# Will this change to a Trainium2 kernel pass its check?

The kernel runs 3 model parts in a row (w2v, aftf, olmo1) on the 8 cores of one Trainium2 chip. It is written with Tile and Bass and kept as a source tree under src/, which a build step joins into one file. The check builds it, runs it in the instruction-level simulator with the race detector on, and compares the outputs with a reference. The source before the change passes.

## The change

~~~diff
--- a/src/common/project.py
+++ b/src/common/project.py
@@ -23,11 +23,14 @@
             ready = s.dve.tick(nc.vector.bn_stats(out=sc[:, 2 + 6 * half : 8 + 6 * half], in_=x[:, cols]))
         ready = norms.rstd(s, nc, sc, p.eps, a["power"][0:T, 0:1], norms.mean_var(s, nc, sc, ready))
         s.dve.wait(ready)
-        ready = s.dve.tick(norms.normalize(nc, z[0:T, :], x[:, :], sc))
-        s.pool.wait(ready)
-        s.pool.tick(nc.gpsimd.tensor_tensor(out=x[:, :], in0=x[:, :], in1=a[p.after][0:T, :], op=ALU.add))
-        s.last(s.dve, z, a.pair[0], a.pair[1])
-        s.last(s.pool, x, a[p.scratch], a["power"], a[p.after])
+        s.dve.tick(norms.normalize(nc, z[0:T, :], x[:, :], sc))
+        s.last(s.dve, x, z, a[p.scratch], a.pair[0], a.pair[1])
+        s.last(s.pool, a["power"])
+def bias(K, p):
+    x, after = K.A[p.x], K.A[p.after]
+    with section(K, "bias_" + p.x) as s:
+        s.pool.tick(K.nc.gpsimd.tensor_tensor(out=x[:, :], in0=x[:, :], in1=after[0 : p.T, :], op=ALU.add))
+        s.last(s.pool, x, after)
 def columns(K, p):
     nc, a, T = K.nc, K.A, p.T
     z, h, vec = a[p.z], a[p.h], a[p.vec]
--- a/src/schedule.py
+++ b/src/schedule.py
@@ -51,6 +51,7 @@
         project.norm(K, A)
         project.columns(K, A)
         gather(K, "hA_d", "hA_s")
+        project.bias(K, A)
         attend.steps(K, both, 4)
         tables.load(K, ACTF.Gelu_apprx_tanh)
         fold = olmo1_fold.Fold(K, 0)
@@ -74,6 +75,7 @@
         project.columns(K, B)
         x1()
         gather(K, "hB_d", "hB_s")
+        project.bias(K, B)
         tables.load(K, ACTF.Exp)
         near.flip(K)
         warm.run(K, 20)
@@ -86,6 +88,7 @@
         for p in (C, D):
             project.columns(K, p)
             gather(K, p.hd, p.h)
+        project.bias(K, P)
         mlp.run(K, B, (3,), (0, 1))
         fold = olmo1_fold.Fold(K, 1)
         olmo1_fold.steps(K, fold, 8)
~~~

## Review

The change moves the addition of the after tile out of project.norm into a new section named bias. The question here is how norm reads before the change, and which tiles it hands over at its end.

~~~text
$ cat -n src/common/project.py | sed -n '1,80p'
1	from src.common import norms
2	from src.common.section import section
3	from src.common.types import ACTF, ALU
4	def matmuls(K, p, loads=()):
5	    nc, a, T = K.nc, K.A, p.T
6	    mix, w = a[p.mix], a[p.w]
7	    with section(K, "project_" + p.x) as s:
8	        for half in range(2):
9	            for r in range(8):
10	                cols = slice(512 * half, 512 * half + 512)
11	                mm = nc.tensor.matmul(a.bank(2 * half)[0:T, :], lhsT=mix[:, r, :], rhs=w[:, r, cols], start=r == 0, stop=r == 7)
12	                if half == r == 0:
13	                    K.stream.put(K, s, loads, s.pe.tick(mm))
14	            s.free(s.pe.tick(mm), a.pair[half])
15	        s.last(s.pe, mix, w)
16	def norm(K, p):
17	    nc, a, T = K.nc, K.A, p.T
18	    x, z, sc = a[p.x], a[p.z], a[p.scratch][0:T, p.row, :]
19	    with section(K, "norm_" + p.x) as s:
20	        for half in range(2):
21	            ps, cols = a.bank(2 * half), slice(512 * half, 512 * half + 512)
22	            s.dve.wait(s.dve.tick(nc.vector.tensor_tensor(out=x[:, cols], in0=x[:, cols], in1=ps[0:T, :], op=ALU.add)))
23	            ready = s.dve.tick(nc.vector.bn_stats(out=sc[:, 2 + 6 * half : 8 + 6 * half], in_=x[:, cols]))
24	        ready = norms.rstd(s, nc, sc, p.eps, a["power"][0:T, 0:1], norms.mean_var(s, nc, sc, ready))
25	        s.dve.wait(ready)
26	        ready = s.dve.tick(norms.normalize(nc, z[0:T, :], x[:, :], sc))
27	        s.pool.wait(ready)
28	        s.pool.tick(nc.gpsimd.tensor_tensor(out=x[:, :], in0=x[:, :], in1=a[p.after][0:T, :], op=ALU.add))
29	        s.last(s.dve, z, a.pair[0], a.pair[1])
30	        s.last(s.pool, x, a[p.scratch], a["power"], a[p.after])
31	def columns(K, p):
32	    nc, a, T = K.nc, K.A, p.T
33	    z, h, vec = a[p.z], a[p.h], a[p.vec]
34	    with section(K, "columns_" + p.h) as s:
35	        for half, clock in enumerate((s.dve, s.act)):
36	            ps, chunks = a.half(p.banks[half]), (range(5), range(5, 8))[half]
37	            for i, k in enumerate(chunks):
38	                x = z[p.at : p.at + T, :].rearrange("p (f k) -> p f k", k=8)[:, :, k]
39	                step = nc.tensor.transpose(ps[:, T * i : T * i + T], x, a["ident"][p.at : p.at + T, p.at : p.at + T])
40	            clock.wait(s.pe.tick(step))
41	            for i, k in enumerate(chunks):
42	                g, b = vec[:, p.gain + k : p.gain + k + 1], vec[:, p.bias + k : p.bias + k + 1]
43	                out, in_ = h[:, k, :], ps[:, T * i : T * i + T]
44	                if half:
45	                    step = nc.scalar.activation(out=out, in_=in_, func=ACTF.Identity, bias=b, scale=g)
46	                else:
47	                    step = nc.vector.tensor_scalar(out=out, in0=in_, scalar1=g, scalar2=b, op0=ALU.mult, op1=ALU.add)
48	            clock.tick(step)
49	            s.last(clock, h, vec, a.pair[p.banks[half] // 2])
50	        s.last(s.pe, z, a["ident"])
~~~

The lines showed that norm hands over z and pair[0], pair[1] on the vector clock and x, scratch, power and after on the pool clock, at lines 29 and 30. The question is what section, tick, wait, last and free do.

~~~text
$ cat -n src/common/section.py | sed -n '1,80p'
1	from contextlib import contextmanager
2	ENGINES = ("tensor", "scalar", "vector", "gpsimd")
3	def whole(t):
4	    return t[tuple(slice(None) for _ in t.shape)]
5	class Clock:
6	    def __init__(self, section, engine, sem):
7	        self.section, self.engine, self.sem, self.n, self.seen = section, engine, sem, 0, {}
8	    def tick(self, step):
9	        step.then_inc(self.sem, 1)
10	        self.n += 1
11	        return self, self.n
12	    def wait(self, *marks):
13	        for clock, n in marks:
14	            if clock.section is self.section and self.seen.get(clock, 0) < n:
15	                self.seen[clock] = n
16	                self.engine.wait_ge(clock.sem, n)
17	class Section:
18	    def __init__(self, nc, sems, done):
19	        self.done, self.at_end, self.loads = done, {}, {}
20	        self.sp = Clock(self, nc.sync, None)
21	        self.clocks = [Clock(self, getattr(nc, e), sem) for e, sem in zip(ENGINES, sems)]
22	        self.pe, self.act, self.dve, self.pool = self.clocks
23	    def free(self, mark, *tensors):
24	        self.done.setdefault((mark[0].sem, mark[1]), []).extend(map(whole, tensors))
25	    def last(self, clock, *tensors):
26	        for t in tensors:
27	            self.at_end[clock, t.name] = t
28	    def close(self):
29	        for (clock, _), t in self.at_end.items():
30	            self.free((clock, clock.n), t)
31	        for c in self.clocks:
32	            if c.n:
33	                self.done.setdefault((c.sem, c.n), [])
34	@contextmanager
35	def section(K, name):
36	    done = {}
37	    with K.nc.named_scope(name), K.tc.tile_critical(name=name, done=done):
38	        s = Section(K.nc, K.sems, done)
39	        yield s
40	        s.close()
~~~

The diff hands power over on the pool clock though norm no longer issues the addition there. The question is which engines norms.rstd, norms.mean_var and norms.normalize use, and which of them touch scratch and power.

~~~text
$ cat -n src/common/norms.py | sed -n '1,60p'
1	from src.common.types import ALU
2	def stats(s, nc, x, sc):
3	    nc.vector.bn_stats(out=sc[:, 2:8], in_=x[:, 0:512])
4	    return s.dve.tick(nc.vector.bn_stats(out=sc[:, 8:14], in_=x[:, 512:1024]))
5	def mean_var(s, nc, sc, *ready):
6	    s.dve.wait(*ready)
7	    return s.dve.tick(nc.vector.bn_aggr(out=sc[:, 0:2], in_=sc[:, 2:14].rearrange("p (a b) -> p a b", a=2)))
8	def rstd(s, nc, sc, eps, power, ready):
9	    v = sc[:, :, 1] if len(sc.shape) == 3 else sc[:, 1:2]
10	    s.pool.wait(ready)
11	    s.pool.wait(s.pool.tick(nc.gpsimd.tensor_scalar(out=v, in0=v, scalar1=float(eps), scalar2=None, op0=ALU.add)))
12	    return s.pool.tick(nc.gpsimd.tensor_tensor(out=v, in0=v, in1=power, op=ALU.pow))
13	def shift(s, nc, sc, ready):
14	    s.pool.wait(ready)
15	    return s.pool.tick(nc.gpsimd.tensor_scalar(out=sc[:, 14:15], in0=sc[:, 0:1], scalar1=sc[:, 1:2], scalar2=-1.0, op0=ALU.mult, op1=ALU.mult))
16	def normalize(nc, z, x, sc):
17	    return nc.vector.tensor_scalar(out=z, in0=x, scalar1=sc[:, 0:1], scalar2=sc[:, 1:2], op0=ALU.subtract, op1=ALU.mult)
~~~

The lines showed that section.py signals completion per clock semaphore and count through done, and that norms.rstd uses power on gpsimd with two pool ticks, while mean_var and normalize run on vector. The question is the order of the schedule and which sections lie between norm and the new bias.

~~~text
$ cat -n src/schedule.py | sed -n '1,80p'
1	from src.aftf import enter, mix, near
2	from src.aftf import groups as aftf_groups
3	from src.aftf import load as aftf_load
4	from src.aftf import plan as aftf_plan
5	from src.common import arena, consts, exchange, finish, mlp, project, stores, tables, warm
6	from src.common.context import Kernel
7	from src.common.types import ACTF
8	from src.olmo1 import down, gateup
9	from src.olmo1 import enter as olmo1_enter
10	from src.olmo1 import fold as olmo1_fold
11	from src.olmo1 import load as olmo1_load
12	from src.olmo1 import plan as olmo1_plan
13	from src.w2v import attend, load, qkv
14	from src.w2v import enter as w2v_enter
15	from src.w2v import config as w2v
16	from src.w2v import plan as w2v_plan
17	from src.w2v.groups import GROUP
18	PLAN = {**consts.PLAN, **w2v_plan.PLAN, **aftf_plan.PLAN, **olmo1_plan.PLAN}
19	def run(tc, ins, outs):
20	    nc = tc.nc
21	    with nc.sbuf_tensor("arena", [128, arena.SIZE // 4], arena.F32) as slab:
22	        K = Kernel(tc, ins, outs, arena.Arena(nc, slab, PLAN))
23	        with tc.manual_schedule():
24	            stages(K)
25	def stages(K):
26	    a, load_ = K.A, K.stream.issue
27	    A, B, (C, D), P = GROUP["A"], GROUP["B"], aftf_groups.STRIPES, aftf_groups.PROJECT
28	    load_(K, "first", load.first(K))
29	    K.read_rank()
30	    load.norm_vectors(K)
31	    consts.make(K)
32	    load_(K, "heads", load.entered(K) + load.heads(K) + aftf_load.positions(K) + load.kept(K))
33	    load.other_vectors(K)
34	    with exchange.round_of(K, 6, "h0_1", "mixA_d", "mixB_d", "hA_d", "pA_d0", "pA_d1"):
35	        load.cast(K, 0, 16)
36	        w2v_enter.run(K)
37	        gather(K, "h0_1", "h0_s")
38	        load.biases(K)
39	        load.cast(K, 16, 39)
40	        near.weigh(K)
41	        qkv.run(K, 0, load.second(K) + olmo1_load.vectors(K) + olmo1_load.gate_up(K, "up00", "up01"))
42	        load.residual(K)
43	        qkv.run(K, 1, olmo1_load.gate_up(K, "gate00"))
44	        load_(K, "olmo1_0", olmo1_load.gate_up(K, "gate01") + aftf_load.vectors(K))
45	        both = attend.Attend(K, (w2v.A, w2v.B))
46	        attend.steps(K, both, 12)
47	        scatter(K, "mixA_d", "mixA_s")
48	        olmo1_load.cast(K)
49	        attend.steps(K, both, 4)
50	        project.matmuls(K, A)
51	        project.norm(K, A)
52	        project.columns(K, A)
53	        gather(K, "hA_d", "hA_s")
54	        attend.steps(K, both, 4)
55	        tables.load(K, ACTF.Gelu_apprx_tanh)
56	        fold = olmo1_fold.Fold(K, 0)
57	        olmo1_fold.steps(K, fold)
58	        mlp.run(K, A, range(4), loads=aftf_load.early(K))
59	        mlp.run(K, A, downs=range(4))
60	        scatter(K, "pA_d0", "pA_s0")
61	        mlp.run(K, A, downs=range(4, 8))
62	        pA = scatter(K, "pA_d1", "pA_s1", later=True)
63	        attend.steps(K, both, 5)
64	        pA()
65	        scatter(K, "mixB_d", "mixB_s")
66	        aftf_load.cast(K)
67	    with exchange.round_of(K, 5, "x1_d", "hB_d", "mix2_d", "h2_d0", "h2_d1"):
68	        finish.run(K, A, ("stg2", 0), olmo1_load.gate_up(K, "up11"))
69	        enter.run(K, a["yA"])
70	        project.matmuls(K, B)
71	        project.columns(K, aftf_groups.ENTER)
72	        x1 = gather(K, "x1_d", "x1_s", later=True)
73	        project.norm(K, B)
74	        project.columns(K, B)
75	        x1()
76	        gather(K, "hB_d", "hB_s")
77	        tables.load(K, ACTF.Exp)
78	        near.flip(K)
79	        warm.run(K, 20)
80	        mix.run(K, aftf_load.late(K))
~~~

The schedule lines showed norm for A at 51, for B at 73. The question is where the after tiles, the x names and the scratch and power tiles are named over the whole source.

~~~text
$ grep -rnE 'after|scratch|"power"|\bp\.x\b' src
src/olmo1/enter.py:9:        s.dve.wait(norms.rstd(s, nc, sc, EPS, a["power"][0:32, 0:1], ready))
src/olmo1/enter.py:12:        s.last(s.pool, a["power"])
src/common/tables.py:4:        s.act.tick(K.nc.scalar.activation(out=K.A["warm"][:, :], in_=K.A["power"][:, :], func=func))
src/common/tables.py:5:        s.last(s.act, K.A["warm"], K.A["power"])
src/common/project.py:7:    with section(K, "project_" + p.x) as s:
src/common/project.py:18:    x, z, sc = a[p.x], a[p.z], a[p.scratch][0:T, p.row, :]
src/common/project.py:19:    with section(K, "norm_" + p.x) as s:
src/common/project.py:24:        ready = norms.rstd(s, nc, sc, p.eps, a["power"][0:T, 0:1], norms.mean_var(s, nc, sc, ready))
src/common/project.py:28:        s.pool.tick(nc.gpsimd.tensor_tensor(out=x[:, :], in0=x[:, :], in1=a[p.after][0:T, :], op=ALU.add))
src/common/project.py:30:        s.last(s.pool, x, a[p.scratch], a["power"], a[p.after])
src/common/consts.py:5:    "power": (203 * KB + 256, (128, 8), F32, 0, 17),
src/common/consts.py:11:    K.nc.gpsimd.memset(K.A["power"][:, :], -0.5)
src/common/consts.py:12:    K.nc.scalar.copy(K.A["warm"][:, :], K.A["power"][:, :])
src/common/finish.py:5:    x, y, rows = a[p.x], a[p.y], slice(p.at, p.at + T)
src/aftf/groups.py:4:PROJECT = SimpleNamespace(T=MINE, mix="mix2_d", w="wo2", x="xC", z="zg2", scratch="stg2", row=1, eps=EPS, after="bd2")
src/aftf/enter.py:10:        s.dve.wait(norms.rstd(s, nc, sc, EPS, a["power"][0:64, 0:1], ready))
src/aftf/enter.py:14:        s.last(s.pool, x, a["xC"], a["bo2"], a["power"])
src/w2v/groups.py:7:        T=g.mine, mix=f"mix{n}_d", w="wo1", x="x" + n, z="zg", h=f"h{n}_s", scratch="stg1", row="AB".index(n), vec="vec1", gain=GM, bias=BM, eps=EPS,
src/w2v/groups.py:8:        after="bd1", banks=banks, hd=f"h{n}_d", wup="wup1", hid="hid" + n, bup=BUP, wdn="wdn1", ps=f"p{n}_s", pd=f"p{n}_d", y="y" + n, at=0,
src/w2v/enter.py:19:        ready = norms.rstd(s, nc, sc, EPS, a["power"][0:ROWS, 0:1], norms.mean_var(s, nc, sc, rows))
src/w2v/enter.py:29:        s.last(s.pool, st, a["power"])
src/w2v/enter.py:38:    ready = norms.rstd(s, nc, st[:, t0:t1, :], EPS, K.A["power"][:, 0 : t1 - t0], ready)
~~~

The grep showed x as xA, xB and xC, after as bd1 and bd2, scratch as stg1 and stg2. The question is how the arena places tiles and what limits their lifetimes.

~~~text
$ cat -n src/common/arena.py | sed -n '1,80p'
1	from src.common.types import BF16, F32
2	SIZE = 207 * 1024
3	PAIRS = 4
4	def width(shape, dtype):
5	    n = 4 if dtype == F32 else 2
6	    for d in shape[1:]:
7	        n *= d
8	    return n
9	def check(plan):
10	    rows = [(o, o + width(s, t), a, b, n) for n, (o, s, t, a, b) in plan.items()]
11	    for i, (lo, hi, a, b, n) in enumerate(rows):
12	        assert hi <= SIZE and lo % 32 == 0, f"{n} ends at {hi}"
13	        for lo2, hi2, a2, b2, n2 in rows[:i]:
14	            assert hi <= lo2 or hi2 <= lo or b < a2 or b2 < a, f"{n} and {n2} share bytes in stages {max(a, a2)}..{min(b, b2)}"
15	class Arena:
16	    def __init__(self, nc, slab, plan):
17	        check(plan)
18	        base = nc.lookup_mloc(slab).addr
19	        self.t = {n: nc.alloc_sbuf_tensor_at(n, list(s), t, offset=base + o) for n, (o, s, t, _, _) in plan.items()}
20	        for name, shape in (("y0_root", [1280, 1024]), ("y1_root0", [256, 1024]), ("y1_root1", [256, 1024]), ("y2_root0", [256, 1536]), ("y2_root1", [256, 512])):
21	            self.t[name] = nc.dram_tensor(name, shape, BF16)
22	        self.pair = [nc.alloc_psum_tensor(f"pair{i}", [128, 2, 512], F32) for i in range(PAIRS)]
23	    def __getitem__(self, name):
24	        return self.t[name]
25	    def bank(self, i):
26	        return self.pair[i // 2][:, i % 2, :]
27	    def half(self, i):
28	        return self.pair[i // 2][:, i % 2, :].bitcast(BF16)
~~~

The arena check refuses overlapping bytes in shared stages. The question is which sections of the schedule from line 80 on lie between norm for P and its new bias after the two columns calls.

~~~text
$ cat -n src/schedule.py | sed -n '80,150p'
80	        mix.run(K, aftf_load.late(K))
81	        scatter(K, "mix2_d", "mix2_s")
82	        mlp.run(K, B, (0, 1))
83	        project.matmuls(K, P, olmo1_load.gate_up(K, "up10", "gate10"))
84	        project.norm(K, P)
85	        mlp.run(K, B, (2,))
86	        for p in (C, D):
87	            project.columns(K, p)
88	            gather(K, p.hd, p.h)
89	        mlp.run(K, B, (3,), (0, 1))
90	        fold = olmo1_fold.Fold(K, 1)
91	        olmo1_fold.steps(K, fold, 8)
92	    with exchange.round_of(K, 7, "p2_0_d0", "p2_0_d1", "z3_d", "pB_d0", "pB_d1", "y0_root", "y1_root0"):
93	        stores.send_stripes(K, a["y0_root"], w2v.A.stripes, a["yA"])
94	        mlp.run(K, C, range(4), range(4), loads=olmo1_load.down(K, "dn00"))
95	        scatter(K, "p2_0_d0", "p2_0_s0")
96	        mlp.run(K, C, downs=range(4, 8))
97	        scatter(K, "p2_0_d1", "p2_0_s1")
98	        mlp.run(K, B, downs=(2, 3, 4))
99	        finish.run(K, C, ("stg2", 2), olmo1_load.gate_up(K, "gate11"))
100	        olmo1_enter.run(K, a["y2"])
101	        mlp.run(K, B, downs=(5, 6))
102	        olmo1_enter.columns(K)
103	        z3 = gather(K, "z3_d", "z3_s", later=True)
104	        mlp.run(K, B, downs=(7,))
105	        mlp.run(K, D, range(4))
106	        down.residual(K)
107	        tables.load(K, ACTF.Silu)
108	        olmo1_fold.steps(K, fold)
109	        warm.run(K, 20)
110	        z3()
111	        scatter(K, "pB_d0", "pB_s0")
112	        scatter(K, "pB_d1", "pB_s1")
113	        stores.send_rows(K, a["y1_root0"], a["y2"][0:32, :])
114	        for q in range(2):
115	            gateup.quarter(K, q, () if q else olmo1_load.down(K, "dn01", "dn10", "dn11"))
116	    names = ("p2_1_d0", "p2_1_d1", "p3_d0", "p3_d1", "y0_root", "y1_root1", "y2_root0", "y2_root1")
117	    with exchange.round_of(K, 8, *names):
118	        for q in range(2, 4):
119	            gateup.quarter(K, q)
120	        stores.store(K, *stores.stripe_moves(K, a["y0_root"], w2v.A.stripes), (K.outs[1][0:256, :], a["y1_root0"][:, :]))
121	        mlp.run(K, D, downs=range(8))
122	        scatter(K, "p2_1_d0", "p2_1_s0")
123	        scatter(K, "p2_1_d1", "p2_1_s1")
124	        finish.run(K, B)
125	        stores.send_stripes(K, a["y0_root"], w2v.B.stripes, a["yB"])
126	        for c in range(4):
127	            down.part(K, c)
128	            if c > 1:
129	                scatter(K, f"p3_d{c - 2}", f"p3_s{c - 2}")
130	        stores.store(K, *stores.stripe_moves(K, a["y0_root"], w2v.B.stripes))
131	        finish.run(K, D)
132	        stores.send_rows(K, a["y1_root1"], a["y2"][32:64, :])
133	        down.total(K, 0)
134	        stores.send_rows(K, a["y2_root0"], a["y3_0"][:, :])
135	        down.total(K, 1)
136	        stores.send_rows(K, a["y2_root1"], a["y3_1"][:, :])
137	        stores.store(K, (K.outs[1][256:512, :], a["y1_root1"][:, :]))
138	    stores.store(K, (K.outs[2][:, 0:1536], a["y2_root0"][:, :]))
139	    stores.store(K, (K.outs[2][:, 1536:2048], a["y2_root1"][:, :]))
140	def gather(K, dst, src, later=False):
141	    return exchange.gather(K, K.A[dst][:, :, :], K.A[src][:, :, :], later)
142	def scatter(K, dst, src, later=False):
143	    return exchange.scatter(K, K.A[dst][:, :, :], K.A[src][:, :, :], later)
~~~

The question is which plan entries or later lines in the source name the tiles xA, xB, xC, bd1, bd2, stg1, stg2, zg and zg2.

~~~text
$ grep -rnE '"(xA|xB|xC|bd1|bd2|stg1|stg2|zg|zg2|x)"' src
src/olmo1/enter.py:6:    sc, z, x = a["stg2"][0:32, 2, :], a["zg2"], y[0:32, :]
src/olmo1/enter.py:11:        s.last(s.dve, y, z, a["stg2"])
src/olmo1/enter.py:15:    z, z3 = a["zg2"], a["z3_s"]
src/schedule.py:68:        finish.run(K, A, ("stg2", 0), olmo1_load.gate_up(K, "up11"))
src/schedule.py:99:        finish.run(K, C, ("stg2", 2), olmo1_load.gate_up(K, "gate11"))
src/aftf/groups.py:3:ENTER = SimpleNamespace(T=MINE, at=0, z="zg2", h="x1_s", vec="vec2", gain=GA, bias=BA, banks=(4, 5))
src/aftf/groups.py:4:PROJECT = SimpleNamespace(T=MINE, mix="mix2_d", w="wo2", x="xC", z="zg2", scratch="stg2", row=1, eps=EPS, after="bd2")
src/aftf/groups.py:7:        T=32, at=32 * h, z="zg2", h=f"h2_s{h}", vec="vec2", gain=GM, bias=BM, banks=((4, 5), (0, 2))[h], hd=f"h2_d{h}", wup="wup2", hid=f"hid2_{h}", bup=BUP,
src/aftf/groups.py:8:        wdn="wdn2", ps=f"p2_{h}_s", pd=f"p2_{h}_d", x="xC", y="y2",
src/aftf/plan.py:22:    "xC": (110 * KB, (64, 1024), F32, 8, 15),
src/aftf/plan.py:23:    "zg2": (205 * KB, (64, 1024), BF16, 8, 15),
src/aftf/plan.py:31:    "bd2": (201 * KB, (64, 1024), BF16, 5, 15),
src/aftf/plan.py:34:    "stg2": (197 * KB + 512, (128, 3, 16), F32, 4, 15),
src/aftf/enter.py:7:    sc = a["stg2"][0:64, 0, :]
src/aftf/enter.py:11:        s.dve.tick(norms.normalize(nc, a["zg2"][:, :], x[:, :], sc))
src/aftf/enter.py:12:        s.pool.tick(nc.gpsimd.tensor_tensor(out=a["xC"][:, :], in0=x[:, :], in1=a["bo2"][:, :], op=ALU.add))
src/aftf/enter.py:13:        s.last(s.dve, x, a["zg2"], a["stg2"])
src/aftf/enter.py:14:        s.last(s.pool, x, a["xC"], a["bo2"], a["power"])
src/aftf/load.py:9:    for n, src in (("bo2", "b_o"), ("bd2", "b_mdown")):
src/w2v/groups.py:7:        T=g.mine, mix=f"mix{n}_d", w="wo1", x="x" + n, z="zg", h=f"h{n}_s", scratch="stg1", row="AB".index(n), vec="vec1", gain=GM, bias=BM, eps=EPS,
src/w2v/groups.py:8:        after="bd1", banks=banks, hd=f"h{n}_d", wup="wup1", hid="hid" + n, bup=BUP, wdn="wdn1", ps=f"p{n}_s", pd=f"p{n}_d", y="y" + n, at=0,
src/w2v/plan.py:25:    "xA": (102 * KB, (64, 1024), F32, 0, 8),
src/w2v/plan.py:26:    "xB": (106 * KB, (96, 1024), F32, 0, 13),
src/w2v/plan.py:48:    "bd1": (68 * KB, (96, 1024), BF16, 0, 13),
src/w2v/plan.py:50:    "stg1": (197 * KB + 768, (128, 2, 16), F32, 4, 13),
src/w2v/plan.py:52:    "zg": (64 * KB, (96, 1024), BF16, 4, 7),
src/w2v/load.py:37:    nc.scalar.dma_start(out=a["bd1"][:, :], in_=i["w2v_b_down"][:].unsqueeze(0).broadcast_to([96, 1024]))
src/w2v/load.py:40:        x = K.A["x" + g.name]
~~~

The lines showed lifetimes by stage: xA 0 to 8, xB and bd1 0 to 13, xC and bd2 up to 15. Section.py opens tile_critical with a done map of semaphore and count. The question is where the docs pages state what done promises for tensors, engines and counts.

~~~text
$ grep -rnE 'done=|`done`|done\[|manual_schedule' docs
(library or docs, not printed)
~~~

The question is how finish.run reads x and y, and on which clock, since x receives its after addition earlier in the program.

~~~text
$ cat -n src/common/finish.py | sed -n '1,40p'
1	from src.common.section import section
2	from src.common.types import ALU
3	def run(K, p, stats=None, loads=()):
4	    nc, a, T = K.nc, K.A, p.T
5	    x, y, rows = a[p.x], a[p.y], slice(p.at, p.at + T)
6	    with section(K, f"finish_{p.y}{p.at}") as s:
7	        for half in range(2):
8	            ps, cols = a.bank(2 * half), slice(512 * half, 512 * half + 512)
9	            pd = a[f"{p.pd}{half}"]
10	            for j in range(4):
11	                for r in range(8):
12	                    mm = nc.tensor.matmul(ps[rows, 128 * j : 128 * j + 128], lhsT=pd[:, r, T * j : T * j + T], rhs=a["ident"][:, :], start=r == 0, stop=r == 7)
13	            full = s.pe.tick(mm)
14	            K.stream.put(K, s, () if half else loads, full)
15	            s.dve.wait(full)
16	            done = s.dve.tick(nc.vector.tensor_tensor(out=y[rows, cols], in0=x[rows, cols], in1=ps[rows, :], op=ALU.add))
17	            if stats:
18	                s.dve.wait(done)
19	                s.dve.tick(nc.vector.bn_stats(out=a[stats[0]][rows, stats[1], 2 + 6 * half : 8 + 6 * half], in_=y[rows, cols]))
20	                s.last(s.dve, a[stats[0]])
21	            s.last(s.pe, pd, a["ident"])
22	        s.last(s.dve, x, y, a.pair[0], a.pair[1])
~~~

The docs grep pointed to docs/trainium-docs/programming-models/02-tile.md, lines 118 to 176, for sections with done; finish.py showed x read on vector at line 16. The question is what waits and counts mean for a section with done.

~~~text
$ cat -n docs/trainium-docs/programming-models/02-tile.md | sed -n '114,178p'
(library or docs, not printed)
~~~

For a section with done=, the page has code behind it that depends on what the body did with a listed tile held until that tile's value is reached, and the values are counted from entry. No lines of attend.py or mlp.py were read, but the name grep shows no quoted xA, xB, xC, bd1 or bd2 there. The remaining question is whether the run agrees.

## Verdict

1. The change moves the addition of after to x from norm (project.py 27-28) into a section bias behind the gathers; x and scratch move to the vector clock.
2. Before, pool.wait(ready) ordered normalize before the addition. Now norm lists x under its last vector tick, normalize; Tile's section rules (02-tile.md 153) make bias on gpsimd wait for that value. finish.py 16 then waits for the pool value of bias. Closed.
3. Scratch: rstd's pool writes (norms.py 11-12) precede normalize through project.py 25, so the vector value covers them. power ends with pool tick 2, the pow. Closed.
4. Overwrite: xA stages 0-8, xB and bd1 0-13, xC and bd2 8-15 and 5-15; arena.py 14 refuses sharing within a stage. Closed.
5. Counts: the pool clock is listed with true totals, 2 in norm and 1 in bias. Closed.
6. The heaviest risk is a reader of x between norm and bias. The greps show x names in norm, finish, enter and w2v/load.py, and the diff in bias; attend.py and mlp.py were not opened, so this is likely, not fully, closed. Values stay equal.

Forecast: passes.

## The check

~~~text
tile_stack_w2v_aftf_olmo1.py: 38 modules, 1263 lines
Relative error of output 0 in the simulator: 3.564e-03
Relative error of output 1 in the simulator: 4.761e-03
Relative error of output 2 in the simulator: 5.818e-03
1 passed
~~~

## What the pass rests on

The run answered the question: the changed kernel passed, with relative errors 3.564e-03, 4.761e-03 and 5.818e-03. The wait chosen is the one of bias on the vector value of normalize, which comes from listing x under s.dve. The gathers ahead of bias likely also hold Pool until columns is done. The question is whether the race detector reports xA once both are gone.

Listing x under s.dve makes bias wait for normalize, the last vector tick of norm, before gpsimd overwrites x. The patch lists x under s.pool, whose last value is the pow tick of rstd, issued ahead of normalize. The gather in front of bias would likely hide the loss, since its send on Pool needs hA_s, which columns makes from z, so bias for A moves directly behind norm. The gpsimd write of xA then has no order against the vector read in normalize, and the race detector should report it.

~~~diff
--- a/src/common/project.py
+++ b/src/common/project.py
@@ -24,8 +24,8 @@
         ready = norms.rstd(s, nc, sc, p.eps, a["power"][0:T, 0:1], norms.mean_var(s, nc, sc, ready))
         s.dve.wait(ready)
         s.dve.tick(norms.normalize(nc, z[0:T, :], x[:, :], sc))
-        s.last(s.dve, x, z, a[p.scratch], a.pair[0], a.pair[1])
-        s.last(s.pool, a["power"])
+        s.last(s.dve, z, a[p.scratch], a.pair[0], a.pair[1])
+        s.last(s.pool, x, a["power"])
 def bias(K, p):
     x, after = K.A[p.x], K.A[p.after]
     with section(K, "bias_" + p.x) as s:
--- a/src/schedule.py
+++ b/src/schedule.py
@@ -49,9 +49,9 @@
         attend.steps(K, both, 4)
         project.matmuls(K, A)
         project.norm(K, A)
+        project.bias(K, A)
         project.columns(K, A)
         gather(K, "hA_d", "hA_s")
-        project.bias(K, A)
         attend.steps(K, both, 4)
         tables.load(K, ACTF.Gelu_apprx_tanh)
         fold = olmo1_fold.Fold(K, 0)
~~~

Data race: the build should succeed, and the race detector should stop the run with a RaceCondition on xA, between the gpsimd tensor_tensor of bias and the vector tensor_scalar of normalize in norm_xA.

~~~text
tile_stack_w2v_aftf_olmo1.py: 38 modules, 1263 lines
E   concourse.bass_interp.WorkerRaceCondition: Worker process crashed during simulation: 2 (exit code 1), 3 (exit code 1), 4 (exit code 1), 5 (exit code 1), 6 (exit code 1), 7 (exit code 1), 8 (exit code 1)
E   Worker 2 raised bass_rust.RaceCondition: Single-core race (core 1)
E   WRITE(timed_kernel/xA_127) without proper synchronization with prior op READ(timed_kernel/xA_127) which is DVE instruction #104, but this WRITE is only synchronized with DVE instructions through #103.
E   Prior Instruction I-1051 : DVE TensorScalarPtr wait:S[steps_gpsimd]>=14 out=[dt.bfloat16@timed_kernel/zg_158_set:[[1024, 64], [1, 1024]]] in=[dt.float32@timed_kernel/xA_127_set:[[1024, 64], [1, 1024]], dt.float32@timed_kernel/stg1_156_set:[[32, 64], [1, 1]], dt.float32@timed_kernel/stg1_156_set+1:[[32, 64], [1, 1]]] op0=AluOpType.subtract reverse0=False op1=AluOpType.mult reverse1=False apply_transpose=False is_tensor_scalar_addr=False is_scalar_tensor_tensor=False is_tensor_tensor_scan=False negate_second_output=False  update:S[steps_vector]++1 layer=timed_kernel/norm_xA
E   Current Instruction I-1057 :  PL TensorTensor wait:S[DVE_88]>=1 out=[dt.float32@timed_kernel/xA_127_set:[[1024, 64], [1, 1024]]] in=[dt.float32@timed_kernel/xA_127_set:[[1024, 64], [1, 1024]], dt.bfloat16@timed_kernel/bd1_154_set:[[1024, 64], [1, 1024]]] op=AluOpType.add  update:S[steps_gpsimd]++1 layer=timed_kernel/bias_xA
E   Prior READ AP: PhysicalAccessPattern(ap=[[1024, 64], [1, 1024]], offset=0, dtype=dt.float32, dynamic_ap_info=None, memref='timed_kernel/xA_127', memsetref='timed_kernel/xA_127_set', shape_register=None, bass_ap=None)
E   Current WRITE AP: PhysicalAccessPattern(ap=[[1024, 64], [1, 1024]], offset=0, dtype=dt.float32, dynamic_ap_info=None, memref='timed_kernel/xA_127', memsetref='timed_kernel/xA_127_set', shape_register=None, bass_ap=None)
E   Shadow view of prior READ:320
E   Shadow view of current WRITE:320
E   Prior Instruction Traceback:
E     File "test_sim_stack_w2v_aftf_olmo1.py", line 1161, in test_tile_stack_w2v_aftf_olmo1
E       _rtest()
E     File "test_sim_stack_w2v_aftf_olmo1.py", line 867, in test_tile_stack_w2v_aftf_olmo1
E       _ret = tile_stack_w2v_aftf_olmo1_kernel(tc, ins, outs)
E     File "src/main.py:6, in tile_stack_w2v_aftf_olmo1_kernel
E       schedule__run(tc, ins, outs)
E     File "src/schedule.py:24, in schedule__run
E       schedule__stages(K)
E     File "src/schedule.py:51, in schedule__stages
E       common_project__norm(K, A)
E     File "src/common/project.py:26, in common_project__norm
E       s.dve.tick(common_norms__normalize(nc, z[0:T, :], x[:, :], sc))
E     File "src/common/norms.py:17, in common_norms__normalize
E       return nc.vector.tensor_scalar(out=z, in0=x, scalar1=sc[:, 0:1], scalar2=sc[:, 1:2], op0=common_types__ALU.subtract, op1=common_types__ALU.mult)
E   Current Instruction Traceback:
E     File "test_sim_stack_w2v_aftf_olmo1.py", line 1161, in test_tile_stack_w2v_aftf_olmo1
E       _rtest()
E     File "test_sim_stack_w2v_aftf_olmo1.py", line 867, in test_tile_stack_w2v_aftf_olmo1
E       _ret = tile_stack_w2v_aftf_olmo1_kernel(tc, ins, outs)
E     File "src/main.py:6, in tile_stack_w2v_aftf_olmo1_kernel
E       schedule__run(tc, ins, outs)
E     File "src/schedule.py:24, in schedule__run
E       schedule__stages(K)
E     File "src/schedule.py:52, in schedule__stages
E       common_project__bias(K, A)
E     File "src/common/project.py:32, in common_project__bias
E       s.pool.tick(K.nc.gpsimd.tensor_tensor(out=x[:, :], in0=x[:, :], in1=after[0 : p.T, :], op=common_types__ALU.add))
E   caused by RuntimeError: in instruction I-1057: OpDebugInfo(OpDebugInfoData { op_name: None, tensorizer_id: None, filename: Some("tile_stack_w2v_aftf_olmo1.py"), lineno: Some(579), bass_funcname: Some("common_project__bias"), kernel_name: Some("test_tile_stack_w2v_aftf_olmo1:timed_kernel/bias_xA"), 
E   (The other workers' errors are in this exception's `raised`, and on stderr.)
1 failed
~~~

## Why

In src/common/project.py the changed norm lists x under s.dve, whose last tick is normalize. By 02-tile.md, code behind a section with done= that depends on what its body did with a listed tile is held until that tile's value; bias, which later writes x on gpsimd, is such code. In the try, norm listed x under s.pool, whose last tick is the pow in norms.rstd, and bias for A stood ahead of columns and gather. That run ended in a RaceCondition: bias's write of xA was synchronized with DVE instructions through #103 only, while normalize's read was #104. Both edits came at once, so the runs do not isolate the listing from the place behind gather. Here the addition held where ordered behind normalize's read, inside norm or in bias, and failed where its synchronization stopped one vector instruction short.

Read before the verdict: src/common/project.py:1-80, src/common/section.py:1-80, src/common/norms.py:1-60, src/schedule.py:1-80, src/common/arena.py:1-80, src/schedule.py:80-150, src/common/finish.py:1-40, docs/trainium-docs/programming-models/02-tile.md:114-178.
